# Will this change to a Trainium2 kernel pass its check?

The kernel runs 3 model parts in a row (glmedge, zamba, falcon3) on the 8 cores of one Trainium2 chip. It is written with Tile and Bass and kept as a source tree under src/, which a build step joins into one file. The check builds it, runs it in the instruction-level simulator with the race detector on, and compares the outputs with a reference. The source before the change passes.

## The change

~~~diff
--- a/src/common/kernel.py
+++ b/src/common/kernel.py
@@ -4,7 +4,6 @@
         self.tc, self.nc, self.ins, self.outs = tc, tc.nc, ins, outs
         self.pe, self.act, self.dve = tc.nc.tensor, tc.nc.scalar, tc.nc.vector
         self.pool, self.sp = tc.nc.gpsimd, tc.nc.sync
-        self.pid = tc.nc.partition_id()
         self.s = sems.allocate(tc)
         self.t, self.placed = arena.place(tc.nc)
         self.psum, self.bank = arena.banks(tc.nc)
--- a/src/common/vectors.py
+++ b/src/common/vectors.py
@@ -11,7 +11,7 @@
     k.sp.dma_start(out=k.t.gain[:], in_=k.ins["glmedge_g_a"].rearrange("(p k) -> p k", k=16)).then_inc(k.s.early, 16)
 def angles(k):
     for tile, name in ((k.t.cosn, "cos"), (k.t.sinn, "sin")):
-        k.sp.dma_start(out=tile[:], in_=k.ins["glmedge_" + name].rearrange("(b p) i -> p b i", p=128)).then_inc(k.s.angles, 16)
+        k.sp.dma_start(out=tile[:], in_=k.ins["glmedge_" + name].rearrange("(p b) i -> p b i", b=3)).then_inc(k.s.angles, 16)
 def load(k):
     t, ins = k.t, k.ins
     put = lambda out, source: k.sp.dma_start(out=out, in_=source).then_inc(k.s.small, 16)
--- a/src/glmedge/attention.py
+++ b/src/glmedge/attention.py
@@ -5,7 +5,7 @@
     t, s, n = k.t, k.s, (b + 1) * 128
     if b == 0:
         k.pe.wait_ge(s.const_pool, consts.MASKS)
-        k.pe.wait_ge(s.tab_act, 2)
+        k.pe.wait_ge(s.prep_dve, 12)
     k.pe.wait_ge(s.qkv_dve, 3 * b + 3)
     for h in range(2):
         ps, u = k.bank[6 + h], 2 * b + h
--- a/src/glmedge/oproj.py
+++ b/src/glmedge/oproj.py
@@ -22,11 +22,11 @@
     t, s, cols, ps = k.t, k.s, slice(b * 128, (b + 1) * 128), bank(k, b)
     k.dve.wait_ge(s.own_pool, 2)
     k.dve.wait_ge(s.oproj_pe, b + 1)
+    k.dve.tensor_tensor(out=t.x1[:, :, cols], in0=ps[:, 0:256].rearrange("p (m t) -> p m t", m=2), in1=t.xT[:, :, cols], op=OP.add).then_inc(s.oproj_dve, 1)
     for m in range(2):
         k.dve.scalar_tensor_tensor(out=t.m_x1[:, b, m * 128:(m + 1) * 128], in0=ps[:, m * 128:(m + 1) * 128], scalar=t.vec[:, vectors.GM + m:vectors.GM + m + 1],
                                    in1=t.xTg[:, m, cols], op0=OP.mult, op1=OP.add).then_inc(s.oproj_dve, 1)
-    k.dve.tensor_tensor(out=t.x1[:, :, cols], in0=ps[:, 0:256].rearrange("p (m t) -> p m t", m=2), in1=t.xT[:, :, cols], op=OP.add).then_inc(s.oproj_dve, 1)
-    k.act.wait_ge(s.oproj_dve, 3 * b + 3)
+    k.act.wait_ge(s.oproj_dve, 3 * b + 1)
     if b == 2:
         k.act.wait_ge(s.ss_pe, 1)
     k.act.activation(_squares(k, b), t.x1[:, :, cols], AF.Square).then_inc(s.oproj_act, 1)
--- a/src/glmedge/order.py
+++ b/src/glmedge/order.py
@@ -4,57 +4,47 @@
 FRONT, REAR = (0, 1), (2, 3)
 def emit(k):
     clock.keep(k, 24, 7)
-    for b in range(3):
+    for b in range(2):
         prep.transpose(k, b)
         prep.statistics(k, b)
+    qkv.project(k, 0, qkv.K)
+    qkv.project(k, 0, qkv.V)
+    prep.transpose(k, 2)
+    prep.statistics(k, 2)
+    qkv.project(k, 1, qkv.K)
+    qkv.project(k, 1, qkv.V)
+    qkv.project(k, 0, qkv.Q0)
+    qkv.project(k, 0, qkv.Q1)
     prep.double(k)
     prep.turn_tables(k)
     norm.spread(k, 0, 5, 6, 3)
     prep.scale_tables(k)
-    clock.keep(k, 40, 7)
-    for i in range(4):
-        qkv.project(k, 0, i)
     qkv.values(k, 0)
-    qkv.project(k, 1, 0)
+    qkv.project(k, 1, qkv.Q0)
     qkv.rotate(k, 0)
-    qkv.project(k, 1, 1)
-    qkv.project(k, 1, 2)
-    attention.scores(k, 0)
-    attention.exponents(k, 0)
-    attention.divide(k, 0)
-    qkv.project(k, 1, 3)
+    qkv.project(k, 1, qkv.Q1)
     qkv.values(k, 1)
-    qkv.project(k, 2, 0)
+    qkv.project(k, 2, qkv.K)
+    attend(k, 0)
+    qkv.project(k, 2, qkv.V)
     qkv.rotate(k, 1)
     attention.transpose(k, 0)
-    qkv.project(k, 2, 1)
+    qkv.project(k, 2, qkv.Q0)
     attention.mix(k, 0)
-    qkv.project(k, 2, 2)
-    attention.scores(k, 1)
-    attention.exponents(k, 1)
-    attention.divide(k, 1)
-    qkv.project(k, 2, 3)
+    attend(k, 1)
+    qkv.project(k, 2, qkv.Q1)
     qkv.values(k, 2)
-    clock.keep(k, 12, 3)
     attention.transpose(k, 1)
     qkv.rotate(k, 2)
     attention.mix(k, 1)
     prep.own(k)
-    attention.scores(k, 2)
-    attention.exponents(k, 2)
-    attention.divide(k, 2)
-    clock.keep(k, 32, 3)
+    attend(k, 2)
     attention.transpose(k, 2)
     attention.mix(k, 2)
-    oproj.project(k, 0)
-    oproj.residual(k, 0)
-    oproj.project(k, 1)
-    oproj.hand_over(k, 0)
-    oproj.residual(k, 1)
-    oproj.project(k, 2)
-    oproj.hand_over(k, 1)
-    oproj.residual(k, 2)
-    oproj.hand_over(k, 2)
+    for b in range(3):
+        oproj.project(k, b)
+        oproj.residual(k, b)
+        oproj.hand_over(k, b)
     oproj.tell(k)
     feed(k, 0)
     feed(k, 1)
@@ -70,6 +60,10 @@
     down.hand_over(k, 0)
     down.project(k, 2, (1, 2, 3))
     down.add(k, 1)
+def attend(k, b):
+    attention.scores(k, b)
+    attention.exponents(k, b)
+    attention.divide(k, b)
 def feed(k, f):
     if f < 3:
         ffn.statistics(k, f)
--- a/src/glmedge/plan.py
+++ b/src/glmedge/plan.py
@@ -5,7 +5,7 @@
     ("x2", "state", 7680, [128, 2, 384], BF16), ("hid", "message", 12928, [128, 6, 384], BF16),
     ("p", "keys", 0, [128, 6, 384], BF16), ("pT", "keys", 4608, [128, 2, 3, 384], BF16), ("junk", "keys", 9216, [128, 2048], BF16),
     ("cosd", "keys", 13312, [128, 3, 128], BF16), ("sind", "keys", 14080, [128, 3, 128], BF16), ("stat", "keys", 14848, [128, 4, 6], F32),
-    ("cosT", "scratch", 0, [128, 384], F32), ("sinT", "scratch", 1536, [128, 384], F32), ("raw", "scratch", 3072, [128, 2, 3, 128], BF16),
+    ("tables", "scratch", 0, [128, 2, 384], F32), ("raw", "scratch", 3072, [128, 2, 3, 128], BF16),
     ("ra", "scratch", 5632, [128, 3, 128], F32), ("rb", "scratch", 7168, [128, 3, 128], F32), ("rot", "scratch", 8704, [128, 3, 384], BF16),
     ("v", "scratch", 11008, [128, 3, 128], BF16),
     ("gs", "scratch", 0, [128, 2, 384], F32), ("us", "scratch", 3072, [128, 2, 384], F32), ("silu", "scratch", 6144, [128, 2, 384], F32),
--- a/src/glmedge/prep.py
+++ b/src/glmedge/prep.py
@@ -1,6 +1,7 @@
 from src.common import consts, norm, vectors
 from src.common.types import AF, BF16, OP
 from src.glmedge import config
+BANKS = (0, 1, 6, 7)
 def fetch(k, b):
     sem = (k.s.x0, k.s.x1, k.s.x2)[b]
     k.sp.dma_start(out=k.t.x[:, b, :], in_=k.ins["glmedge_x"][b * 128:(b + 1) * 128, :]).then_inc(sem, 16)
@@ -21,9 +22,9 @@
         k.dve.wait_ge(s.tab_dve, 1)
     k.pe.wait_ge((s.x0, s.x1, s.x2)[b], 16)
     for g in range(4):
-        n, half = 4 * b + g, k.bank[g % 2][:].bitcast(BF16)
-        if n >= 2:
-            k.pe.wait_ge(s.prep_dve, n - 1)
+        n, half = 4 * b + g, k.bank[BANKS[g]][:].bitcast(BF16)
+        if n >= 4:
+            k.pe.wait_ge(s.prep_dve, n - 3)
         for i in range(4):
             last = k.pe.transpose(half[:, i * 128:(i + 1) * 128], chunks[:, :, 4 * g + i], t.ident[:])
         last.then_inc(s.prep_pe, 1)
@@ -38,20 +39,19 @@
     k.act.wait_ge(k.s.const_dve, consts.IDENT)
     norm.root(k, slice(b, b + 1), config.FEATURES, config.EPS, 2 * b)
 def scale_tables(k):
-    k.dve.wait_ge(k.s.tab_act, 2)
+    k.dve.wait_ge(k.s.tab_act, 1)
     k.dve.wait_ge(k.s.bc_act, 3)
-    for table in (k.t.cosT, k.t.sinT):
-        k.dve.tensor_tensor(out=table[:], in0=table[:], in1=k.t.bc[:, 0:3, :].rearrange("p b t -> p (b t)"), op=OP.mult).then_inc(k.s.tab_dve, 1)
+    rows = k.t.bc[:, 0:3, :].rearrange("p b t -> p (b t)").unsqueeze(1).to_broadcast([128, 2, 384])
+    k.dve.tensor_tensor(out=k.t.tables[:], in0=k.t.tables[:], in1=rows, op=OP.mult).then_inc(k.s.tab_dve, 1)
 def turn_tables(k):
-    t, s = k.t, k.s
+    t, s, half = k.t, k.s, k.bank[4][:].bitcast(BF16)
     k.pe.wait_ge(s.tab_dve, 3)
-    for i, (bank, of, to) in enumerate(((4, t.cosd, t.cosT), (6, t.sind, t.sinT))):
-        half = k.bank[bank][:].bitcast(BF16)
+    for i, of in enumerate((t.cosd, t.sind)):
         for b in range(3):
-            last = k.pe.transpose(half[:, b * 128:(b + 1) * 128], of[:, b, :], t.ident[:])
-        last.then_inc(s.tab_pe, 1)
-        k.act.wait_ge(s.tab_pe, i + 1)
-        k.act.copy(to[:], half[:, 0:384]).then_inc(s.tab_act, 1)
+            last = k.pe.transpose(half[:, (3 * i + b) * 128:(3 * i + b + 1) * 128], of[:, b, :], t.ident[:])
+    last.then_inc(s.tab_pe, 1)
+    k.act.wait_ge(s.tab_pe, 1)
+    k.act.copy(t.tables[:].rearrange("p i (q b) -> p i b q", b=3), half[:, 0:768].rearrange("p (i b q) -> p i b q", i=2, b=3)).then_inc(s.tab_act, 1)
 def own(k):
     t, s, half = k.t, k.s, k.bank[5][:].bitcast(BF16)
     k.pe.wait_ge(s.small, vectors.SMALL)
--- a/src/glmedge/qkv.py
+++ b/src/glmedge/qkv.py
@@ -1,23 +1,27 @@
 from src.common import consts, matmul, stream
 from src.common.types import AF, OP
 from src.glmedge import plan
+K, Q0, Q1, V = range(4)
 def project(k, b, i):
     t, s, ps = k.t, k.s, k.bank[2 + b % 2]
     kv, q = stream.view(k, plan.WKV, 2, 16, 128), stream.view(k, plan.WQ, 16, 256)
     x, out = t.xg[:, :, b * 128:(b + 1) * 128], ps[:, i * 128:(i + 1) * 128]
-    if i == 0:
+    if i == K:
         if b == 0:
             k.pe.wait_ge(s.full[plan.WKV], 32)
         elif b == 2:
             k.pe.wait_ge(s.v_act, 1)
         k.pe.wait_ge(s.prep_dve, 4 * b + 4)
-    elif (i, b) == (1, 0):
+    elif (i, b) == (Q0, 0):
         k.pe.wait_ge(s.full[plan.WQ], 32)
-    if i < 3:
-        w = kv[:, 0] if i == 0 else q[:, :, i * 128 - 128:i * 128]
-        matmul.run(k, out, [(w[:, c, :], x[:, c, :]) for c in range(16)])
+    if i == V:
+        matmul.run(k, out, [(x[:, c, :], kv[:, 1, c, :]) for c in range(16)])
         return
-    matmul.run(k, out, [(x[:, c, :], kv[:, 1, c, :]) for c in range(16)]).then_inc(s.qkv_pe, 1)
+    w = kv[:, 0] if i == K else q[:, :, i * 128 - 128:i * 128]
+    last = matmul.run(k, out, [(w[:, c, :], x[:, c, :]) for c in range(16)])
+    if i < Q1:
+        return
+    last.then_inc(s.qkv_pe, 1)
     k.act.wait_ge(s.qkv_pe, b + 1)
     if b == 2:
         k.act.wait_ge(s.qkv_dve, 3)
@@ -25,18 +29,18 @@
 def rotate(k, b):
     t, s, ps = k.t, k.s, k.bank[4]
     three, cols = [128, 3, 128], slice(b * 128, (b + 1) * 128)
-    table = lambda a: a[:, cols].unsqueeze(1).to_broadcast(three)
+    table = lambda i: t.tables[:, i, cols].unsqueeze(1).to_broadcast(three)
     k.pe.wait_ge(s.const_dve, consts.PERM)
-    k.pe.wait_ge(s.tab_act, 2)
+    k.pe.wait_ge(s.tab_act, 1)
     k.pe.wait_ge(s.qkv_act, b + 1)
     k.pe.wait_ge(s.qkv_dve, 3 * b)
     k.pe.matmul(ps[:, 0:384], t.perm[:], t.raw[:, b % 2].rearrange("p i t -> p (i t)"), start=True, stop=True).then_inc(s.perm_pe, 1)
     k.dve.wait_ge(s.qkv_act, b + 1)
-    k.dve.wait_ge(s.tab_dve, 5)
+    k.dve.wait_ge(s.tab_dve, 4)
     k.dve.wait_ge(s.qkv_dve, 3 * b)
-    k.dve.tensor_tensor(out=t.ra[:], in0=t.raw[:, b % 2], in1=table(t.cosT), op=OP.mult).then_inc(s.qkv_dve, 1)
+    k.dve.tensor_tensor(out=t.ra[:], in0=t.raw[:, b % 2], in1=table(0), op=OP.mult).then_inc(s.qkv_dve, 1)
     k.dve.wait_ge(s.perm_pe, b + 1)
-    k.dve.tensor_tensor(out=t.rb[:], in0=ps[:, 0:384].rearrange("p (i t) -> p i t", i=3), in1=table(t.sinT), op=OP.mult).then_inc(s.qkv_dve, 1)
+    k.dve.tensor_tensor(out=t.rb[:], in0=ps[:, 0:384].rearrange("p (i t) -> p i t", i=3), in1=table(1), op=OP.mult).then_inc(s.qkv_dve, 1)
     k.dve.wait_ge(s.qkv_dve, 3 * b + 2)
     k.dve.tensor_tensor(out=t.rot[:, :, cols], in0=t.ra[:], in1=t.rb[:], op=OP.add).then_inc(s.qkv_dve, 1)
 def values(k, b):
--- a/src/schedule.py
+++ b/src/schedule.py
@@ -12,13 +12,20 @@
 from src.zamba import prep as zprep
 FRONT, REAR = (0, 1), (2, 3)
 def start(k):
+    kv, q = loads.first(k)
+    o, gate, up = loads.early(k)
+    prep.fetch(k, 0)
     vectors.gain(k)
-    for b in range(3):
-        prep.fetch(k, b)
+    prep.fetch(k, 1)
+    stream.emit(k, [kv])
+    prep.fetch(k, 2)
+    stream.emit(k, [q])
     vectors.angles(k)
-    stream.emit(k, loads.first(k))
+    stream.emit(k, [o, gate])
+    k.pid = k.sp.partition_id()
     vectors.load(k)
-    for layer_loads in (loads.early, zloads.pair, loads.late, vectors.steps, zloads.early, floads.keys, zloads.last, floads.loads, floads.last):
+    stream.emit(k, [up])
+    for layer_loads in (zloads.pair, loads.late, vectors.steps, zloads.early, floads.keys, zloads.last, floads.loads, floads.last):
         stream.emit(k, layer_loads(k))
     k.act.preload_act_table_set(norm.TABLE)
     exchange.enter(k)
~~~

## Review

No result has been printed yet, so the diff is the sole source so far. It reorders projections, moves the partition id read, merges cosT and sinT into one tile named tables, and changes PSUM banks in prep. How does src/glmedge/prep.py order its transposes, banks 0 and 1, tables and semaphore counts before the change?

~~~text
$ cat -n src/glmedge/prep.py | sed -n '1,67p'
1	from src.common import consts, norm, vectors
2	from src.common.types import AF, BF16, OP
3	from src.glmedge import config
4	def fetch(k, b):
5	    sem = (k.s.x0, k.s.x1, k.s.x2)[b]
6	    k.sp.dma_start(out=k.t.x[:, b, :], in_=k.ins["glmedge_x"][b * 128:(b + 1) * 128, :]).then_inc(sem, 16)
7	def gain(k):
8	    t, s = k.t, k.s
9	    k.dve.wait_ge(s.early, 16)
10	    k.dve.tensor_copy(t.gainf[:], t.gain[:]).then_inc(s.tab_dve, 1)
11	def double(k):
12	    t, s = k.t, k.s
13	    k.dve.wait_ge(s.angles, 32)
14	    for to, of in ((t.cosd, t.cosn), (t.sind, t.sinn)):
15	        k.dve.tensor_copy(to[:, :, 0:64].rearrange("p b (i two) -> p b i two", two=2), of[:].unsqueeze(3).to_broadcast([128, 3, 32, 2])).then_inc(s.tab_dve, 1)
16	def transpose(k, b):
17	    t, s = k.t, k.s
18	    chunks = t.x[:, b, :].rearrange("p (q k) -> p q k", k=16)
19	    if b == 0:
20	        k.pe.wait_ge(s.const_dve, consts.IDENT)
21	        k.dve.wait_ge(s.tab_dve, 1)
22	    k.pe.wait_ge((s.x0, s.x1, s.x2)[b], 16)
23	    for g in range(4):
24	        n, half = 4 * b + g, k.bank[g % 2][:].bitcast(BF16)
25	        if n >= 2:
26	            k.pe.wait_ge(s.prep_dve, n - 1)
27	        for i in range(4):
28	            last = k.pe.transpose(half[:, i * 128:(i + 1) * 128], chunks[:, :, 4 * g + i], t.ident[:])
29	        last.then_inc(s.prep_pe, 1)
30	        k.dve.wait_ge(s.prep_pe, n + 1)
31	        k.dve.tensor_tensor(out=t.xg[:, 4 * g:4 * g + 4, b * 128:(b + 1) * 128], in0=half[:, 0:512].rearrange("p (i t) -> p i t", i=4),
32	                            in1=t.gainf[:, 4 * g:4 * g + 4].unsqueeze(2).to_broadcast([128, 4, 128]), op=OP.mult).then_inc(s.prep_dve, 1)
33	def statistics(k, b):
34	    k.act.wait_ge((k.s.x0, k.s.x1, k.s.x2)[b], 16)
35	    k.act.wait_ge(k.s.stat_act, b)
36	    k.act.activation(k.t.junk[:], k.t.x[:, b, :], AF.Square, accum_out=k.t.ss[:, b:b + 1]).then_inc(k.s.stat_act, 1)
37	    k.act.wait_ge(k.s.stat_act, b + 1)
38	    k.act.wait_ge(k.s.const_dve, consts.IDENT)
39	    norm.root(k, slice(b, b + 1), config.FEATURES, config.EPS, 2 * b)
40	def scale_tables(k):
41	    k.dve.wait_ge(k.s.tab_act, 2)
42	    k.dve.wait_ge(k.s.bc_act, 3)
43	    for table in (k.t.cosT, k.t.sinT):
44	        k.dve.tensor_tensor(out=table[:], in0=table[:], in1=k.t.bc[:, 0:3, :].rearrange("p b t -> p (b t)"), op=OP.mult).then_inc(k.s.tab_dve, 1)
45	def turn_tables(k):
46	    t, s = k.t, k.s
47	    k.pe.wait_ge(s.tab_dve, 3)
48	    for i, (bank, of, to) in enumerate(((4, t.cosd, t.cosT), (6, t.sind, t.sinT))):
49	        half = k.bank[bank][:].bitcast(BF16)
50	        for b in range(3):
51	            last = k.pe.transpose(half[:, b * 128:(b + 1) * 128], of[:, b, :], t.ident[:])
52	        last.then_inc(s.tab_pe, 1)
53	        k.act.wait_ge(s.tab_pe, i + 1)
54	        k.act.copy(to[:], half[:, 0:384]).then_inc(s.tab_act, 1)
55	def own(k):
56	    t, s, half = k.t, k.s, k.bank[5][:].bitcast(BF16)
57	    k.pe.wait_ge(s.small, vectors.SMALL)
58	    for m in range(2):
59	        for b in range(3):
60	            k.pe.transpose(half[:, m * 384 + b * 128:m * 384 + (b + 1) * 128], t.xown[:, b, m * 128:(m + 1) * 128], t.ident[:])
61	    vectors.turn(k, half[:, 768:800])
62	    k.act.wait_ge(s.vec_pe, 1)
63	    k.act.copy(t.vec[:], half[:, 768:800]).then_inc(s.own_act, 1)
64	    k.act.copy(t.xT[:], half[:, 0:768].rearrange("p (m t) -> p m t", m=2)).then_inc(s.own_act, 1)
65	    k.pool.wait_ge(s.own_act, 2)
66	    for m in range(2):
67	        k.pool.tensor_scalar(out=t.xTg[:, m, :], in0=t.xT[:, m, :], scalar1=t.vec[:, vectors.GM + m:vectors.GM + m + 1], scalar2=None, op0=OP.mult).then_inc(s.own_pool, 1)
~~~

The change rewrites src/glmedge/qkv.py around project. Which semaphores does it wait on and raise, and what do values and rotate read?

~~~text
$ cat -n src/glmedge/qkv.py | sed -n '1,44p'
1	from src.common import consts, matmul, stream
2	from src.common.types import AF, OP
3	from src.glmedge import plan
4	def project(k, b, i):
5	    t, s, ps = k.t, k.s, k.bank[2 + b % 2]
6	    kv, q = stream.view(k, plan.WKV, 2, 16, 128), stream.view(k, plan.WQ, 16, 256)
7	    x, out = t.xg[:, :, b * 128:(b + 1) * 128], ps[:, i * 128:(i + 1) * 128]
8	    if i == 0:
9	        if b == 0:
10	            k.pe.wait_ge(s.full[plan.WKV], 32)
11	        elif b == 2:
12	            k.pe.wait_ge(s.v_act, 1)
13	        k.pe.wait_ge(s.prep_dve, 4 * b + 4)
14	    elif (i, b) == (1, 0):
15	        k.pe.wait_ge(s.full[plan.WQ], 32)
16	    if i < 3:
17	        w = kv[:, 0] if i == 0 else q[:, :, i * 128 - 128:i * 128]
18	        matmul.run(k, out, [(w[:, c, :], x[:, c, :]) for c in range(16)])
19	        return
20	    matmul.run(k, out, [(x[:, c, :], kv[:, 1, c, :]) for c in range(16)]).then_inc(s.qkv_pe, 1)
21	    k.act.wait_ge(s.qkv_pe, b + 1)
22	    if b == 2:
23	        k.act.wait_ge(s.qkv_dve, 3)
24	    k.act.copy(t.raw[:, b % 2], ps[:, 0:384].rearrange("p (i t) -> p i t", i=3)).then_inc(s.qkv_act, 1)
25	def rotate(k, b):
26	    t, s, ps = k.t, k.s, k.bank[4]
27	    three, cols = [128, 3, 128], slice(b * 128, (b + 1) * 128)
28	    table = lambda a: a[:, cols].unsqueeze(1).to_broadcast(three)
29	    k.pe.wait_ge(s.const_dve, consts.PERM)
30	    k.pe.wait_ge(s.tab_act, 2)
31	    k.pe.wait_ge(s.qkv_act, b + 1)
32	    k.pe.wait_ge(s.qkv_dve, 3 * b)
33	    k.pe.matmul(ps[:, 0:384], t.perm[:], t.raw[:, b % 2].rearrange("p i t -> p (i t)"), start=True, stop=True).then_inc(s.perm_pe, 1)
34	    k.dve.wait_ge(s.qkv_act, b + 1)
35	    k.dve.wait_ge(s.tab_dve, 5)
36	    k.dve.wait_ge(s.qkv_dve, 3 * b)
37	    k.dve.tensor_tensor(out=t.ra[:], in0=t.raw[:, b % 2], in1=table(t.cosT), op=OP.mult).then_inc(s.qkv_dve, 1)
38	    k.dve.wait_ge(s.perm_pe, b + 1)
39	    k.dve.tensor_tensor(out=t.rb[:], in0=ps[:, 0:384].rearrange("p (i t) -> p i t", i=3), in1=table(t.sinT), op=OP.mult).then_inc(s.qkv_dve, 1)
40	    k.dve.wait_ge(s.qkv_dve, 3 * b + 2)
41	    k.dve.tensor_tensor(out=t.rot[:, :, cols], in0=t.ra[:], in1=t.rb[:], op=OP.add).then_inc(s.qkv_dve, 1)
42	def values(k, b):
43	    k.act.wait_ge(k.s.norm_act, 2 * b + 2)
44	    k.act.activation(k.t.v[:, b, :], k.bank[2 + b % 2][:, 384:512], AF.Copy, scale=k.t.rs[:, b:b + 1]).then_inc(k.s.v_act, 1)
~~~

Of the counts in the two files printed so far, v_act is raised in qkv.values, while norm_act is waited on there but not raised. Which banks, tiles and counts do root and spread in src/common/norm.py use?

~~~text
$ cat -n src/common/norm.py | sed -n '1,36p'
1	from src.common.types import AF, F32
2	TABLE = "natural_log_exp_and_others"
3	PLAN = [
4	    ("ss", "state", 13824, [128, 12], F32), ("rs", "state", 13888, [128, 12], F32), ("eight", "state", 13952, [128, 8], F32),
5	    ("bc", "state", 9216, [128, 6, 128], F32),
6	]
7	def eps_tile(k, eps):
8	    return {1e-6: k.t.eps6, 1e-5: k.t.eps5}[eps]
9	def gathered(k, n, parts, width, eps):
10	    k.act.wait_ge(k.s.norm_act, 3 * n - 3)
11	    k.act.activation(k.t.eight[:], parts, AF.Copy, accum_out=k.t.ss[:, n:n + 1]).then_inc(k.s.norm_act, 1)
12	    root(k, slice(n, n + 1), width, eps, 3 * n - 2)
13	def root(k, cols, width, eps, before):
14	    t, s = k.t, k.s
15	    k.act.wait_ge(s.norm_act, before)
16	    k.act.activation(t.rs[:, cols], t.ss[:, cols], AF.Ln, bias=eps_tile(k, eps)[:], scale=1.0 / width).then_inc(s.norm_act, 1)
17	    k.act.wait_ge(s.norm_act, before + 1)
18	    k.act.activation(t.rs[:, cols], t.rs[:, cols], AF.Exp, scale=-0.5).then_inc(s.norm_act, 1)
19	def spread(k, n, bank, ready, count=1, first=0):
20	    t, s, ps = k.t, k.s, k.bank[bank][:, first:first + 128 * count]
21	    k.pe.wait_ge(s.norm_act, ready)
22	    k.pe.wait_ge(s.bc_act, n)
23	    for i in range(count):
24	        last = k.pe.matmul(ps[:, i * 128:(i + 1) * 128], t.rs[:, n + i:n + i + 1].to_broadcast([128, 128]), t.identf[:], start=True, stop=True)
25	    last.then_inc(s.norm_pe, count)
26	    k.act.wait_ge(s.norm_pe, n + count)
27	    k.act.copy(t.bc[:, n % 6:n % 6 + count, :], ps.rearrange("p (i t) -> p i t", i=count)).then_inc(s.bc_act, count)
28	def partial(k, squares, out, last=True):
29	    blocks = squares.shape[1]
30	    for m in range(blocks):
31	        ins = k.pe.matmul(out, squares[:, m, :], k.t.ones[:, 0:1], start=m == 0, stop=m == blocks - 1)
32	    if last:
33	        ins.then_inc(k.s.ss_pe, 1)
34	def attach(k, count, ps, message):
35	    k.dve.wait_ge(k.s.ss_pe, count)
36	    k.dve.tensor_copy(message.bitcast(F32), ps).then_inc(k.s.ss_dve, 1)
~~~

The diff swaps tab_act for prep_dve in attention.scores, and prep.py shows both counts. Which banks and tiles do scores, exponents, divide, transpose and mix use, and what waits stand before each?

~~~text
$ cat -n src/glmedge/attention.py | sed -n '1,53p'
1	from src.common import consts, exchange, softmax
2	from src.common.types import BF16
3	from src.glmedge import config
4	def scores(k, b):
5	    t, s, n = k.t, k.s, (b + 1) * 128
6	    if b == 0:
7	        k.pe.wait_ge(s.const_pool, consts.MASKS)
8	        k.pe.wait_ge(s.tab_act, 2)
9	    k.pe.wait_ge(s.qkv_dve, 3 * b + 3)
10	    for h in range(2):
11	        ps, u = k.bank[6 + h], 2 * b + h
12	        if b > 0:
13	            k.pe.wait_ge(s.att_act, u - 1)
14	        k.pe.matmul(ps[:, :n], t.rot[:, 1 + h, b * 128:(b + 1) * 128], t.rot[:, 0, :n], start=True, stop=False)
15	        k.pe.matmul(ps[:, n - 128:n], t.ident[:], t.mask[:], start=False, stop=True).then_inc(s.att_pe, 1)
16	def exponents(k, b):
17	    t, s, n, two = k.t, k.s, (b + 1) * 128, slice(2 * b, 2 * b + 2)
18	    k.dve.wait_ge(s.att_pe, 2 * b + 2)
19	    softmax.shift(k, k.psum[:, 6:8, 0:n], [t.stat[:, i, two] for i in range(4)], config.SCALE, s.att_max, 2 * b)
20	    k.act.wait_ge(s.att_max, 2 * b + 2)
21	    for u in (2 * b, 2 * b + 1):
22	        softmax.exponent(k, t.p[:, u, :n], k.bank[6 + u % 2][:, :n], t.stat[:, 1, u:u + 1], t.stat[:, 2, u:u + 1], config.SCALE).then_inc(s.att_act, 1)
23	def divide(k, b):
24	    t, s, n, two = k.t, k.s, (b + 1) * 128, slice(2 * b, 2 * b + 2)
25	    k.dve.wait_ge(s.att_act, 2 * b + 2)
26	    rows = [(t.p[:, u, :n], t.stat[:, 3, u:u + 1]) for u in (2 * b, 2 * b + 1)]
27	    softmax.divide(k, rows, [t.stat[:, i, two] for i in range(4)], s.att_dve, 3 * b)
28	def transpose(k, b):
29	    t, s, half = k.t, k.s, k.bank[0][:].bitcast(BF16)
30	    k.pe.wait_ge(s.prep_dve, 12)
31	    k.pe.wait_ge(s.att_pt, b)
32	    for h in range(2):
33	        k.pe.wait_ge(s.att_dve, 3 * b + h + 2)
34	        for r in range(b + 1):
35	            last = k.pe.transpose(half[:, h * 384 + r * 128:h * 384 + (r + 1) * 128], t.p[:, 2 * b + h, r * 128:(r + 1) * 128], t.ident[:])
36	    last.then_inc(s.att_tp, 1)
37	    k.act.wait_ge(s.att_tp, b + 1)
38	    k.act.copy(t.pT[:, :, 0:b + 1, b * 128:(b + 1) * 128], half[:, 0:768].rearrange("p (h r t) -> p h r t", h=2, r=3)[:, :, 0:b + 1, :]).then_inc(s.att_pt, 1)
39	def mix(k, b):
40	    t, s, ps = k.t, k.s, k.bank[1]
41	    k.pe.wait_ge(s.v_act, b + 1)
42	    k.pe.wait_ge(s.att_mix, b)
43	    k.pe.wait_ge(s.att_pt, b + 1)
44	    for h in range(2):
45	        for r in range(b + 1):
46	            last = k.pe.matmul(ps[:, h * 128:(h + 1) * 128], t.v[:, r, :], t.pT[:, h, r, b * 128:(b + 1) * 128], start=r == 0, stop=r == b)
47	    last.then_inc(s.att_pv, 1)
48	    k.act.wait_ge(s.att_pv, b + 1)
49	    k.act.copy(t.m_mix[:, b, :], ps[:, 0:256]).then_inc(s.att_mix, 1)
50	    k.pool.wait_ge(s.att_mix, b + 1)
51	    if b == 0:
52	        k.pool.wait_ge(s.entered, 16)
53	    exchange.send(k, exchange.MIX, b, t.m_mix[:, b, :], s.sent)
~~~

The diff moves the x1 addition ahead of the m_x1 pair and lowers a wait to 3 * b + 1. Who reads oproj_dve and the bank in src/glmedge/oproj.py, and with which counts?

~~~text
$ cat -n src/glmedge/oproj.py | sed -n '1,42p'
1	from src.common import exchange, matmul, norm, stream, vectors
2	from src.common.types import AF, OP
3	from src.glmedge import plan
4	def bank(k, b):
5	    return k.bank[3 - b % 2]
6	def _squares(k, b):
7	    return k.t.sq[:, b % 2]
8	def project(k, b):
9	    s, w = k.s, stream.view(k, plan.WO, 16, 256)
10	    if b == 0:
11	        k.pe.wait_ge(s.full[plan.WO], 32)
12	    k.pe.wait_ge(s.v_act, (2, 3, 3)[b])
13	    if b == 2:
14	        k.pe.wait_ge(s.ss_dve, 1)
15	    k.pe.wait_ge(s.recv[exchange.MIX][b], 16)
16	    heads = exchange.place(k, exchange.MIX, b)
17	    for m in range(2):
18	        pairs = [(w[:, c, m * 128:(m + 1) * 128], heads[:, c // 2, c % 2 * 128:c % 2 * 128 + 128]) for c in range(16)]
19	        last = matmul.run(k, bank(k, b)[:, m * 128:(m + 1) * 128], pairs)
20	    last.then_inc(s.oproj_pe, 1)
21	def residual(k, b):
22	    t, s, cols, ps = k.t, k.s, slice(b * 128, (b + 1) * 128), bank(k, b)
23	    k.dve.wait_ge(s.own_pool, 2)
24	    k.dve.wait_ge(s.oproj_pe, b + 1)
25	    for m in range(2):
26	        k.dve.scalar_tensor_tensor(out=t.m_x1[:, b, m * 128:(m + 1) * 128], in0=ps[:, m * 128:(m + 1) * 128], scalar=t.vec[:, vectors.GM + m:vectors.GM + m + 1],
27	                                   in1=t.xTg[:, m, cols], op0=OP.mult, op1=OP.add).then_inc(s.oproj_dve, 1)
28	    k.dve.tensor_tensor(out=t.x1[:, :, cols], in0=ps[:, 0:256].rearrange("p (m t) -> p m t", m=2), in1=t.xT[:, :, cols], op=OP.add).then_inc(s.oproj_dve, 1)
29	    k.act.wait_ge(s.oproj_dve, 3 * b + 3)
30	    if b == 2:
31	        k.act.wait_ge(s.ss_pe, 1)
32	    k.act.activation(_squares(k, b), t.x1[:, :, cols], AF.Square).then_inc(s.oproj_act, 1)
33	def hand_over(k, b):
34	    s, ps = k.s, bank(k, b)
35	    k.pe.wait_ge(s.oproj_act, b + 1)
36	    norm.partial(k, _squares(k, b), ps[:, 256:257])
37	    norm.attach(k, b + 1, ps[:, 256:257], k.t.m_x1[:, b, 256:])
38	    k.pool.wait_ge(s.ss_dve, b + 1)
39	    exchange.send(k, exchange.X1, b, k.t.m_x1[:, b, :], s.sent)
40	def tell(k):
41	    k.pool.wait_ge(k.s.oproj_pe, 3)
42	    exchange.tell(k, 0, exchange.MIX)
~~~

oproj.py shows that ACT waited for 3 * b + 3, which covered both m_x1 writes, and the change leaves 3 * b + 1. ACT's wait no longer counts the m_x1 writes of its own block. Which library files speak of the race detector or of completion in order?

~~~text
$ grep -rnE 'race.?detector|happens.before|vector.?clock|in.order complet|complet\w* in (program )?order' lib/concourse
(library or docs, not printed)
~~~

The diff also changes angles in src/common/vectors.py. Through which engine do load and steps there issue their transfers, and are waits placed on small and angles?

~~~text
$ cat -n src/common/vectors.py | sed -n '1,35p'
1	import concourse.bass as bass
2	from src.common.types import BF16, F32
3	PLAN = [
4	    ("rows", "const", 4864, [32, 128], BF16), ("vec", "const", 5120, [128, 32], F32), ("heads", "const", 5248, [128, 3, 8], BF16),
5	    ("gain", "const", 5312, [128, 16], BF16), ("gainf", "const", 5344, [128, 16], F32), ("wdt", "const", 5408, [128, 16, 8], BF16),
6	    ("cosn", "const", 5664, [128, 3, 32], BF16), ("sinn", "const", 5856, [128, 3, 32], BF16), ("xown", "state", 12288, [128, 3, 256], BF16),
7	]
8	GM, ZA, GO, FA, COS, SIN, TAPS = 0, 2, 4, 8, 10, 11, 12
9	SMALL = 16 * 16
10	def gain(k):
11	    k.sp.dma_start(out=k.t.gain[:], in_=k.ins["glmedge_g_a"].rearrange("(p k) -> p k", k=16)).then_inc(k.s.early, 16)
12	def angles(k):
13	    for tile, name in ((k.t.cosn, "cos"), (k.t.sinn, "sin")):
14	        k.sp.dma_start(out=tile[:], in_=k.ins["glmedge_" + name].rearrange("(b p) i -> p b i", p=128)).then_inc(k.s.angles, 16)
15	def load(k):
16	    t, ins = k.t, k.ins
17	    put = lambda out, source: k.sp.dma_start(out=out, in_=source).then_inc(k.s.small, 16)
18	    put(t.xown[:], ins["glmedge_x"].rearrange("(b p) d -> p b d", p=128)[:, :, bass.ds(k.pid * 256, 256)])
19	    for row, n, name in ((GM, 2, "glmedge_g_m"), (ZA, 2, "zamba_g_a"), (GO, 4, "zamba_g_o"), (FA, 2, "falcon3_g_a")):
20	        put(t.rows[row:row + n, :], ins[name].rearrange("(m p) -> m p", p=128))
21	    put(t.rows[COS:COS + 1, :], ins["falcon3_cos"][:, :])
22	    put(t.rows[SIN:SIN + 1, :], ins["falcon3_sin"][:, :])
23	    taps, pair = ins["zamba_taps"], k.pid // 2
24	    for b in range(4):
25	        put(t.rows[TAPS + 4 * b:TAPS + 4 * b + 4, :], taps[:, bass.ds(k.pid * 512 + b * 128, 128)])
26	    put(t.rows[TAPS + 16:TAPS + 20, 0:64], taps[:, bass.ds(pair * 64 + 4096, 64)])
27	    put(t.rows[TAPS + 16:TAPS + 20, 64:128], taps[:, bass.ds(pair * 64 + 4352, 64)])
28	    for i, name in enumerate(("dt_bias", "a_log", "skip")):
29	        put(t.heads[:, i, :], ins["zamba_" + name][:].unsqueeze(0).to_broadcast([128, 8]))
30	def steps(k):
31	    k.sp.dma_start(out=k.t.wdt[:], in_=k.ins["zamba_w_dt"].rearrange("(k p) c -> p k c", p=128)).then_inc(k.s.steps, 16)
32	    return []
33	def turn(k, half):
34	    k.pe.wait_ge(k.s.small, SMALL)
35	    k.pe.transpose(half, k.t.rows[:], k.t.ident[0:32, 0:32]).then_inc(k.s.vec_pe, 1)
~~~

The oproj_dve count must be known completely. Which lines of src name oproj_dve, oproj_act or ss_pe?

~~~text
$ grep -rnE 'oproj_dve|oproj_act|ss_pe' src
src/common/norm.py:33:        ins.then_inc(k.s.ss_pe, 1)
src/common/norm.py:35:    k.dve.wait_ge(k.s.ss_pe, count)
src/common/sems.py:8:    oproj_pe oproj_dve oproj_act ss_pe ss_dve
src/zamba/gate.py:26:    k.act.wait_ge(s.ss_pe, 6 + b)
src/zamba/gate.py:40:    k.dve.wait_ge(s.ss_pe, 7 + b)
src/zamba/conv.py:24:    k.dve.wait_ge(s.ss_pe, 6)
src/glmedge/down.py:34:    k.act.wait_ge(s.ss_pe, (2, 3, 4)[b])
src/glmedge/oproj.py:27:                                   in1=t.xTg[:, m, cols], op0=OP.mult, op1=OP.add).then_inc(s.oproj_dve, 1)
src/glmedge/oproj.py:28:    k.dve.tensor_tensor(out=t.x1[:, :, cols], in0=ps[:, 0:256].rearrange("p (m t) -> p m t", m=2), in1=t.xT[:, :, cols], op=OP.add).then_inc(s.oproj_dve, 1)
src/glmedge/oproj.py:29:    k.act.wait_ge(s.oproj_dve, 3 * b + 3)
src/glmedge/oproj.py:31:        k.act.wait_ge(s.ss_pe, 1)
src/glmedge/oproj.py:32:    k.act.activation(_squares(k, b), t.x1[:, :, cols], AF.Square).then_inc(s.oproj_act, 1)
src/glmedge/oproj.py:35:    k.pe.wait_ge(s.oproj_act, b + 1)
~~~

hand_over writes ps[:, 256:257] of the bank the m_x1 operations read at ps[:, 0:256], so its matmul at oproj.py line 36 may meet the m_x1 reads at lines 26 and 27. Does race_detector.pyi say whether the check works by semaphore order or by simulated time?

~~~text
$ cat -n lib/concourse/race_detector.pyi | sed -n '1,80p'
(library or docs, not printed)
~~~

The arena decides whether a bank name stands for one physical PSUM bank. Where does src/common/arena.py define the banks that oproj.bank returns and prep indexes?

~~~text
$ grep -rnE 'psum|bank|PLAN|def ' src/common/arena.py
19:def place(nc):
21:    for plan in (consts.PLAN, vectors.PLAN, norm.PLAN, exchange.PLAN, stream.PLAN, outputs.PLAN, glmedge.PLAN, zamba.PLAN, falcon3.PLAN):
32:def banks(nc):
33:    psum = nc.alloc_psum_tensor("psum", [128, 8, 512], F32)
34:    return psum, [psum[:, i, :] for i in range(8)]
~~~

arena.py lines 33 and 34 make each bank one [128, 512] F32 slice of PSUM, and race_detector.pyi lines 44 to 46 put under PsumBankConflict two engines' accesses to the same bank and the same group of 32 partitions with no order between them, reads too, even where their bytes differ. The m_x1 reads lost the wait that held back hand_over's matmul. Does the run report this unordered pair on one bank?

## Verdict

1. The change puts x1 before both m_x1 operations in oproj.residual and lowers the ACT wait from 3 * b + 3 to 3 * b + 1.
2. Before, ACT's Square waited for all three DVE operations; PE's hand_over waits for oproj_act, so every DVE read of ps[:, 0:256] preceded PE's write to ps[:, 256:257].
3. Now, for b = 0, count 1 covers x1; m_x1 raises counts 2 and 3, for which nothing on the ACT to PE path waits. attach waits for ss_pe after the matmul, too late.
4. Both accesses use bank 3 - b % 2 on all 128 partitions. PsumBankConflict ignores byte overlap and asks for order: this should fire, a data race.
5. Table layout: position 3q + b returns to column 3q + b; tables fills the same 3072 bytes; tab_act ends at 1 and tab_dve at 4, as their waits ask.
6. Prep banks: n - 3 covers the read four groups earlier; scores waits for prep_dve 12 before banks 6 and 7.
7. qkv_pe rises at Q1, after V; bank 2 reuse waits for v_act 1 and rotate(0)'s qkv_act 1.
8. partition_id is read on SP before vectors.load.

Forecast: data race.

## The check

~~~text
tile_stack_glmedge_zamba_falcon3.py: 46 modules, 1600 lines
E   concourse.bass_interp.WorkerRaceCondition: Worker process crashed during simulation: 1 (exit code 1), 2 (exit code 1), 3 (exit code 1), 4 (exit code 1), 5 (exit code 1), 6 (exit code 1), 8 (exit code 1)
E   Worker 1 raised bass_rust.PsumBankConflict: PSUM bank conflict (core 0): PE WRITE(psum) and the earlier DVE READ(psum) both use PSUM bank 3, partitions 0-31, and nothing orders them: the earlier instruction is DVE instruction #54 and engine PE is only synchronized with DVE instructions through #53. Two engines may not access one 2048-byte PSUM bank within the same 32-partition quadrant at the same time, reads included and whether or not their bytes overlap (here partitions 0-127 on DVE and 0-127 on PE): the bank is one single-ported RAM per partition and the hardware does not arbitrate. On trn2 the NEFF runs to completion and NRT reports TRAINIUM_NC_ERROR_TYPE_PSUM_COLLISION (NRT_EXEC_COMPLETED_WITH_ERR, code 1004), a colliding read can return corrupted data and a colliding Activation or DVE write is mostly dropped; measured for every pairing of a PE write, an Activation read or write and a DVE read or write in one block, clean across quadrants and across banks. Order the two with a semaphore wait, or put them on different banks. (neuron-cc's scheduler fences such pairs, in a pas
E   Prior Instruction I-925 : DVE TensorScalarPtr out=[dt.bfloat16@timed_kernel/m_x1_123_set:[[774, 128], [1, 128]]] in=[dt.float32@psum_set+1536:[[4096, 128], [1, 128]], dt.float32@timed_kernel/vec_106_set:[[32, 128], [1, 1]], dt.float32@timed_kernel/xTg_132_set:[[768, 128], [1, 128]]] op0=AluOpType.mult reverse0=False op1=AluOpType.add reverse1=False apply_transpose=False is_tensor_scalar_addr=False is_scalar_tensor_tensor=True is_tensor_tensor_scan=False negate_second_output=False  update:S[oproj_dve]++1 layer=timed_kernel
E   Current Instruction I-930 :  PE Matmult wait:S[oproj_act]>=1 out=[dt.float32@psum_set+1792:[[4096, 128], [1, 1]]] in=[dt.bfloat16@timed_kernel/ones_98_set:[[128, 128], [1, 1]], dt.bfloat16@timed_kernel/sq_151_set:[[512, 128], [1, 128]]] start_tensor_calc=True stop_tensor_calc=False tile_size=(128, 128) tile_position=(0, 0)  layer=timed_kernel
E   Prior READ AP: PhysicalAccessPattern(ap=[[4096, 128], [1, 128]], offset=1536, dtype=dt.float32, dynamic_ap_info=None, memref='psum', memsetref='psum_set', shape_register=None, bass_ap=None)
E   Current WRITE AP: PhysicalAccessPattern(ap=[[4096, 128], [1, 1]], offset=1792, dtype=dt.float32, dynamic_ap_info=None, memref='psum', memsetref='psum_set', shape_register=None, bass_ap=None)
E   Prior Instruction Traceback:
E     File "test_sim_stack_glmedge_zamba_falcon3.py", line 1161, in test_tile_stack_glmedge_zamba_falcon3
E       _rtest()
E     File "test_sim_stack_glmedge_zamba_falcon3.py", line 867, in test_tile_stack_glmedge_zamba_falcon3
E       _ret = tile_stack_glmedge_zamba_falcon3_kernel(tc, ins, outs)
E     File "src/main.py:16, in tile_stack_glmedge_zamba_falcon3_kernel
E       schedule__run(tc, ins, outs)
E     File "src/schedule.py:146, in schedule__run
E       glmedge_order__emit(k)
E     File "src/glmedge/order.py:46, in glmedge_order__emit
E       glmedge_oproj__residual(k, b)
E     File "src/glmedge/oproj.py:27, in glmedge_oproj__residual
E       k.dve.scalar_tensor_tensor(out=t.m_x1[:, b, m * 128:(m + 1) * 128], in0=ps[:, m * 128:(m + 1) * 128], scalar=t.vec[:, common_vectors__GM + m:common_vectors__GM + m + 1],
E   Current Instruction Traceback:
E     File "test_sim_stack_glmedge_zamba_falcon3.py", line 1161, in test_tile_stack_glmedge_zamba_falcon3
E       _rtest()
E     File "test_sim_stack_glmedge_zamba_falcon3.py", line 867, in test_tile_stack_glmedge_zamba_falcon3
E       _ret = tile_stack_glmedge_zamba_falcon3_kernel(tc, ins, outs)
E     File "src/main.py:16, in tile_stack_glmedge_zamba_falcon3_kernel
E       schedule__run(tc, ins, outs)
E     File "src/schedule.py:146, in schedule__run
E       glmedge_order__emit(k)
E     File "src/glmedge/order.py:47, in glmedge_order__emit
E       glmedge_oproj__hand_over(k, b)
E     File "src/glmedge/oproj.py:36, in glmedge_oproj__hand_over
E       common_norm__partial(k, glmedge_oproj___squares(k, b), ps[:, 256:257])
E     File "src/common/norm.py:31, in common_norm__partial
E       ins = k.pe.matmul(out, squares[:, m, :], k.t.ones[:, 0:1], start=m == 0, stop=m == blocks - 1)
E   (The other workers' errors are in this exception's `raised`, and on stderr.)
1 failed
~~~

## Finding the cause

The run answered the question: PsumBankConflict on core 0 names the PE write at norm.py line 31 and the earlier DVE read in residual, on bank 3, with PE synchronized through DVE instruction #53 and the read being #54. What are the exact lines of residual and hand_over in the changed file that a wait must enter?

~~~text
$ cat -n src/glmedge/oproj.py | sed -n '21,42p'
21	def residual(k, b):
22	    t, s, cols, ps = k.t, k.s, slice(b * 128, (b + 1) * 128), bank(k, b)
23	    k.dve.wait_ge(s.own_pool, 2)
24	    k.dve.wait_ge(s.oproj_pe, b + 1)
25	    k.dve.tensor_tensor(out=t.x1[:, :, cols], in0=ps[:, 0:256].rearrange("p (m t) -> p m t", m=2), in1=t.xT[:, :, cols], op=OP.add).then_inc(s.oproj_dve, 1)
26	    for m in range(2):
27	        k.dve.scalar_tensor_tensor(out=t.m_x1[:, b, m * 128:(m + 1) * 128], in0=ps[:, m * 128:(m + 1) * 128], scalar=t.vec[:, vectors.GM + m:vectors.GM + m + 1],
28	                                   in1=t.xTg[:, m, cols], op0=OP.mult, op1=OP.add).then_inc(s.oproj_dve, 1)
29	    k.act.wait_ge(s.oproj_dve, 3 * b + 1)
30	    if b == 2:
31	        k.act.wait_ge(s.ss_pe, 1)
32	    k.act.activation(_squares(k, b), t.x1[:, :, cols], AF.Square).then_inc(s.oproj_act, 1)
33	def hand_over(k, b):
34	    s, ps = k.s, bank(k, b)
35	    k.pe.wait_ge(s.oproj_act, b + 1)
36	    norm.partial(k, _squares(k, b), ps[:, 256:257])
37	    norm.attach(k, b + 1, ps[:, 256:257], k.t.m_x1[:, b, 256:])
38	    k.pool.wait_ge(s.ss_dve, b + 1)
39	    exchange.send(k, exchange.X1, b, k.t.m_x1[:, b, :], s.sent)
40	def tell(k):
41	    k.pool.wait_ge(k.s.oproj_pe, 3)
42	    exchange.tell(k, 0, exchange.MIX)
~~~

The read showed residual at lines 21 to 32 with x1 first and ACT waiting for 3 * b + 1, and hand_over at line 35 with PE waiting only for oproj_act before line 36 writes the bank. Does a PE wait for all three DVE reads, placed ahead of that matmul, clear the reported pair while ACT keeps its early start?

The message is PsumBankConflict: PE's matmul from norm.partial (norm.py line 31, called at oproj.py line 36) writes ps[:, 256:257] in bank 3 while DVE instruction #54, the first scalar_tensor_tensor of residual (oproj.py line 27), reads the same bank, and PE is synchronized with DVE only through #53. For b = 0, x1 raises oproj_dve to 1, ACT passes its wait at line 29, Square raises oproj_act to 1, and PE passes line 35. The two m_x1 operations raise oproj_dve to 2 and 3, which nothing on that path waits for. The lowered wait, 3 * b + 1 in place of 3 * b + 3, together with the moved x1 line, set it off.

~~~diff
--- a/src/glmedge/oproj.py
+++ b/src/glmedge/oproj.py
@@ -33,6 +33,7 @@
 def hand_over(k, b):
     s, ps = k.s, bank(k, b)
     k.pe.wait_ge(s.oproj_act, b + 1)
+    k.pe.wait_ge(s.oproj_dve, 3 * b + 3)
     norm.partial(k, _squares(k, b), ps[:, 256:257])
     norm.attach(k, b + 1, ps[:, 256:257], k.t.m_x1[:, b, 256:])
     k.pool.wait_ge(s.ss_dve, b + 1)
~~~

The check likely passes. For each b, PE holds the partial matmul until oproj_dve reaches 3 * b + 3, so both m_x1 reads of the bank are ordered before it, and ACT still starts Square after x1 alone. No cycle is added, since DVE raises those counts before attach waits for ss_pe.

~~~text
tile_stack_glmedge_zamba_falcon3.py: 46 modules, 1601 lines
Relative error of output 0 in the simulator: 4.443e-03
Relative error of output 1 in the simulator: 6.790e-03
Relative error of output 2 in the simulator: 7.848e-03
1 passed
~~~

## Why

In src/glmedge/oproj.py the change put x1 ahead of both m_x1 operations and lowered ACT's wait on oproj_dve from 3 * b + 3 to 3 * b + 1. For b = 0, Square, and through oproj_act the matmul of hand_over, then waited for x1 alone of these three. That matmul writes ps[:, 256:257] in bank 3, which the m_x1 operations read at ps[:, 0:256]. The failed run reported PsumBankConflict: DVE read #54, PE synchronized with DVE only through #53. With a PE wait for 3 * b + 3 added and the ACT wait still lowered, the check passed.

The matmul of hand_over failed when the waits before it covered only the first of residual's three DVE reads, and held when they covered all three, through ACT's wait before the change or PE's own in the passing version.

Read before the verdict: src/glmedge/prep.py:1-67, src/glmedge/qkv.py:1-44, src/common/norm.py:1-36, src/glmedge/attention.py:1-53, src/glmedge/oproj.py:1-42, src/common/vectors.py:1-35, lib/concourse/race_detector.pyi:1-80.
